# Will this change to a Trainium2 kernel pass its check?

The kernel runs 3 model parts in a row (glmedge, zamba, falcon3) on the 8 cores of one Trainium2 chip. It is written with Tile and Bass and kept as a source tree under src/, which a build step joins into one file. The check builds it, runs it in the instruction-level simulator with the race detector on, and compares the outputs with a reference. The source before the change passes.

## The change

~~~diff
--- a/src/common/vectors.py
+++ b/src/common/vectors.py
@@ -6,7 +6,7 @@
     ("cosn", "const", 5664, [128, 3, 32], BF16), ("sinn", "const", 5856, [128, 3, 32], BF16), ("xown", "state", 12288, [128, 3, 256], BF16),
 ]
 GM, ZA, GO, FA, COS, SIN, TAPS = 0, 2, 4, 8, 10, 11, 12
-SMALL = 16 * 16
+SMALL = 16 * 12
 def gain(k):
     k.sp.dma_start(out=k.t.gain[:], in_=k.ins["glmedge_g_a"].rearrange("(p k) -> p k", k=16)).then_inc(k.s.early, 16)
 def angles(k):
@@ -18,15 +18,17 @@
     put(t.xown[:], ins["glmedge_x"].rearrange("(b p) d -> p b d", p=128)[:, :, bass.ds(k.pid * 256, 256)])
     for row, n, name in ((GM, 2, "glmedge_g_m"), (ZA, 2, "zamba_g_a"), (GO, 4, "zamba_g_o"), (FA, 2, "falcon3_g_a")):
         put(t.rows[row:row + n, :], ins[name].rearrange("(m p) -> m p", p=128))
+    yield
     put(t.rows[COS:COS + 1, :], ins["falcon3_cos"][:, :])
     put(t.rows[SIN:SIN + 1, :], ins["falcon3_sin"][:, :])
     taps, pair = ins["zamba_taps"], k.pid // 2
-    for b in range(4):
-        put(t.rows[TAPS + 4 * b:TAPS + 4 * b + 4, :], taps[:, bass.ds(k.pid * 512 + b * 128, 128)])
-    put(t.rows[TAPS + 16:TAPS + 20, 0:64], taps[:, bass.ds(pair * 64 + 4096, 64)])
-    put(t.rows[TAPS + 16:TAPS + 20, 64:128], taps[:, bass.ds(pair * 64 + 4352, 64)])
+    put(t.rows[TAPS:TAPS + 16, :], taps[:, bass.ds(k.pid * 512, 512)].rearrange("j (b c) -> b j c", b=4))
+    pg = taps[:, 4096:4608].rearrange("j (i c) -> j i c", i=2)[:, :, bass.ds(pair * 64, 64)]
+    put(t.rows[TAPS + 16:TAPS + 20, :].rearrange("j (i c) -> j i c", i=2), pg)
+    yield
     for i, name in enumerate(("dt_bias", "a_log", "skip")):
         put(t.heads[:, i, :], ins["zamba_" + name][:].unsqueeze(0).to_broadcast([128, 8]))
+    yield
 def steps(k):
     k.sp.dma_start(out=k.t.wdt[:], in_=k.ins["zamba_w_dt"].rearrange("(k p) c -> p k c", p=128)).then_inc(k.s.steps, 16)
     return []
--- a/src/glmedge/ffn.py
+++ b/src/glmedge/ffn.py
@@ -9,7 +9,7 @@
     k.act.wait_ge(k.s.recv[exchange.X1][b], 16)
     norm.gathered(k, 3 + b, exchange.sums(k, exchange.X1, b), config.FEATURES, config.EPS)
 def spread(k, b):
-    k.pe.wait_ge(k.s.own_act, 2)
+    k.pe.wait_ge(k.s.ss_dve, 3)
     norm.spread(k, 3 + b, 5, 3 * b + 9)
 def project(k, f, up):
     s, (b, half) = k.s, STEPS[f]
--- a/src/glmedge/oproj.py
+++ b/src/glmedge/oproj.py
@@ -31,9 +31,9 @@
         k.act.wait_ge(s.ss_pe, 1)
     k.act.activation(_squares(k, b), t.x1[:, :, cols], AF.Square).then_inc(s.oproj_act, 1)
 def hand_over(k, b):
-    s, ps = k.s, k.bank[1][:, 384 + b:385 + b]
+    s, ps = k.s, k.bank[5][:, 448 + b:449 + b]
     if b == 0:
-        k.pe.wait_ge(s.att_mix, 3)
+        k.pe.wait_ge(s.own_act, 2)
     k.pe.wait_ge(s.oproj_act, b + 1)
     norm.partial(k, _squares(k, b), ps)
     norm.attach(k, b + 1, ps, k.t.m_x1[:, b, 256:])
--- a/src/glmedge/order.py
+++ b/src/glmedge/order.py
@@ -31,17 +31,20 @@
     attention.transpose(k, 0)
     qkv.project(k, 2, qkv.Q0)
     attention.mix(k, 0)
+    prep.own(k)
     attend(k, 1)
     qkv.project(k, 2, qkv.Q1)
     qkv.values(k, 2)
     attention.transpose(k, 1)
     qkv.rotate(k, 2)
     attention.mix(k, 1)
-    prep.own(k)
     attend(k, 2)
+    oproj.project(k, 0)
+    oproj.residual(k, 0)
     attention.transpose(k, 2)
+    oproj.hand_over(k, 0)
     attention.mix(k, 2)
-    for b in range(3):
+    for b in (1, 2):
         oproj.project(k, b)
         oproj.residual(k, b)
         oproj.hand_over(k, b)
--- a/src/schedule.py
+++ b/src/schedule.py
@@ -19,12 +19,13 @@
     prep.fetch(k, 1)
     stream.emit(k, [kv])
     prep.fetch(k, 2)
+    k.pid = k.sp.partition_id()
     stream.emit(k, [q])
     vectors.angles(k)
-    stream.emit(k, [o, gate])
-    k.pid = k.sp.partition_id()
-    vectors.load(k)
-    stream.emit(k, [up])
+    small = vectors.load(k)
+    for load in (o, gate, up):
+        stream.emit(k, [load])
+        next(small)
     for layer_loads in (zloads.pair, loads.late, vectors.steps, zloads.early, floads.keys, zloads.last, floads.loads, floads.last):
         stream.emit(k, layer_loads(k))
     k.act.preload_act_table_set(norm.TABLE)
~~~

## Review

The diff moves hand_over's partial sums from bank 1 column 384 to bank 5 column 448, replaces its att_mix wait by own_act, and interleaves output projection with attention in order.py. This look opens src/glmedge/oproj.py, which the diff edits: which tiles, banks and semaphores do project, residual and hand_over use?

~~~text
$ cat -n src/glmedge/oproj.py | sed -n '1,60p'
1	from src.common import exchange, matmul, norm, stream, vectors
2	from src.common.types import AF, OP
3	from src.glmedge import plan
4	def bank(k, b):
5	    return k.bank[3 - b % 2]
6	def _squares(k, b):
7	    return k.t.sq[:, b % 2]
8	def project(k, b):
9	    s, w = k.s, stream.view(k, plan.WO, 16, 256)
10	    if b == 0:
11	        k.pe.wait_ge(s.full[plan.WO], 32)
12	    k.pe.wait_ge(s.v_act, (2, 3, 3)[b])
13	    if b == 2:
14	        k.pe.wait_ge(s.oproj_dve, 3)
15	    k.pe.wait_ge(s.recv[exchange.MIX][b], 16)
16	    heads = exchange.place(k, exchange.MIX, b)
17	    for m in range(2):
18	        pairs = [(w[:, c, m * 128:(m + 1) * 128], heads[:, c // 2, c % 2 * 128:c % 2 * 128 + 128]) for c in range(16)]
19	        last = matmul.run(k, bank(k, b)[:, m * 128:(m + 1) * 128], pairs)
20	    last.then_inc(s.oproj_pe, 1)
21	def residual(k, b):
22	    t, s, cols, ps = k.t, k.s, slice(b * 128, (b + 1) * 128), bank(k, b)
23	    k.dve.wait_ge(s.own_pool, 2)
24	    k.dve.wait_ge(s.oproj_pe, b + 1)
25	    k.dve.tensor_tensor(out=t.x1[:, :, cols], in0=ps[:, 0:256].rearrange("p (m t) -> p m t", m=2), in1=t.xT[:, :, cols], op=OP.add).then_inc(s.oproj_dve, 1)
26	    for m in range(2):
27	        k.dve.scalar_tensor_tensor(out=t.m_x1[:, b, m * 128:(m + 1) * 128], in0=ps[:, m * 128:(m + 1) * 128], scalar=t.vec[:, vectors.GM + m:vectors.GM + m + 1],
28	                                   in1=t.xTg[:, m, cols], op0=OP.mult, op1=OP.add).then_inc(s.oproj_dve, 1)
29	    k.act.wait_ge(s.oproj_dve, 3 * b + 1)
30	    if b == 2:
31	        k.act.wait_ge(s.ss_pe, 1)
32	    k.act.activation(_squares(k, b), t.x1[:, :, cols], AF.Square).then_inc(s.oproj_act, 1)
33	def hand_over(k, b):
34	    s, ps = k.s, k.bank[1][:, 384 + b:385 + b]
35	    if b == 0:
36	        k.pe.wait_ge(s.att_mix, 3)
37	    k.pe.wait_ge(s.oproj_act, b + 1)
38	    norm.partial(k, _squares(k, b), ps)
39	    norm.attach(k, b + 1, ps, k.t.m_x1[:, b, 256:])
40	    k.pool.wait_ge(s.ss_dve, b + 1)
41	    exchange.send(k, exchange.X1, b, k.t.m_x1[:, b, :], s.sent)
42	def tell(k):
43	    k.pool.wait_ge(k.s.oproj_pe, 3)
44	    exchange.tell(k, 0, exchange.MIX)
~~~

oproj.py uses bank 3 for b=0 and 2, bank 2 for b=1; project waits on v_act, recv and oproj_dve, hand_over now on own_act and oproj_act. Since the diff moves project and residual of block 0 ahead of attention.transpose of block 2 and puts sums in bank 5, who else uses banks, att_mix, own_act, own_pool, v_act, ss_pe or ss_dve in src/glmedge?

~~~text
$ grep -rnE 'bank\[|bank\(|att_mix|own_act|own_pool|own_pe|own_dve|v_act|ss_pe|ss_dve' src/glmedge
src/glmedge/down.py:10:        k.pe.wait_ge(s.att_mix, 3)
src/glmedge/down.py:11:        k.pe.wait_ge(s.ss_dve, 3)
src/glmedge/down.py:16:    partial.groups(k, b, b, span, (0, 1, 2), weights, features, (s.down_pe, s.down_act, s.down_dve))
src/glmedge/down.py:18:        k.pool.wait_ge(s.down_act, 2 * b + 2)
src/glmedge/down.py:19:        k.pool.wait_ge(s.down_dve, 2 * b + 2)
src/glmedge/down.py:22:    t, s, cols, ps = k.t, k.s, slice(b * 128, (b + 1) * 128), k.bank[6 + b % 2]
src/glmedge/down.py:26:        k.pe.wait_ge(s.ss_dve, 4)
src/glmedge/down.py:34:    k.act.wait_ge(s.ss_pe, (2, 3, 4)[b])
src/glmedge/down.py:37:    s, ps = k.s, k.bank[6 + b % 2]
src/glmedge/down.py:43:    k.pool.wait_ge(s.ss_dve, 4 + b)
src/glmedge/down.py:50:    outputs.turn(k, 0, b, k.t.x2, k.bank[5][:])
src/glmedge/attention.py:11:        ps, u = k.bank[6 + h], 2 * b + h
src/glmedge/attention.py:22:        softmax.exponent(k, t.p[:, u, :n], k.bank[6 + u % 2][:, :n], t.stat[:, 1, u:u + 1], t.stat[:, 2, u:u + 1], config.SCALE).then_inc(s.att_act, 1)
src/glmedge/attention.py:29:    t, s, half = k.t, k.s, k.bank[0][:].bitcast(BF16)
src/glmedge/attention.py:40:    t, s, ps = k.t, k.s, k.bank[1]
src/glmedge/attention.py:41:    k.pe.wait_ge(s.v_act, b + 1)
src/glmedge/attention.py:42:    k.pe.wait_ge(s.att_mix, b)
src/glmedge/attention.py:49:    k.act.copy(t.m_mix[:, b, :], ps[:, 0:256]).then_inc(s.att_mix, 1)
src/glmedge/attention.py:50:    k.pool.wait_ge(s.att_mix, b + 1)
src/glmedge/ffn.py:12:    k.pe.wait_ge(k.s.own_act, 2)
src/glmedge/ffn.py:28:        last = matmul.run(k, k.bank[BANKS[f % 2][up]][:, j * 128:(j + 1) * 128], pairs)
src/glmedge/ffn.py:37:        k.dve.tensor_tensor(out=three(to[:, i]), in0=three(k.bank[BANKS[i][up]][:, 0:384]), in1=bc, op=OP.mult).then_inc(s.ffn_dve, 1)
src/glmedge/qkv.py:6:    t, s, ps = k.t, k.s, k.bank[2 + b % 2]
src/glmedge/qkv.py:13:            k.pe.wait_ge(s.v_act, 1)
src/glmedge/qkv.py:28:    k.act.copy(t.raw[:, b % 2], ps[:, 0:384].rearrange("p (i t) -> p i t", i=3)).then_inc(s.qkv_act, 1)
src/glmedge/qkv.py:30:    t, s, ps = k.t, k.s, k.bank[4]
src/glmedge/qkv.py:35:    k.pe.wait_ge(s.qkv_act, b + 1)
src/glmedge/qkv.py:38:    k.dve.wait_ge(s.qkv_act, b + 1)
src/glmedge/qkv.py:48:    k.act.activation(k.t.v[:, b, :], k.bank[2 + b % 2][:, 384:512], AF.Copy, scale=k.t.rs[:, b:b + 1]).then_inc(k.s.v_act, 1)
src/glmedge/prep.py:25:        n, half = 4 * b + g, k.bank[BANKS[g]][:].bitcast(BF16)
src/glmedge/prep.py:47:    t, s, half = k.t, k.s, k.bank[4][:].bitcast(BF16)
src/glmedge/prep.py:56:    t, s, half = k.t, k.s, k.bank[5][:].bitcast(BF16)
src/glmedge/prep.py:63:    k.act.copy(t.vec[:], half[:, 768:800]).then_inc(s.own_act, 1)
src/glmedge/prep.py:64:    k.act.copy(t.xT[:], half[:, 0:768].rearrange("p (m t) -> p m t", m=2)).then_inc(s.own_act, 1)
src/glmedge/prep.py:65:    k.pool.wait_ge(s.own_act, 2)
src/glmedge/prep.py:67:        k.pool.tensor_scalar(out=t.xTg[:, m, :], in0=t.xT[:, m, :], scalar1=t.vec[:, vectors.GM + m:vectors.GM + m + 1], scalar2=None, op0=OP.mult).then_inc(s.own_pool, 1)
src/glmedge/oproj.py:4:def bank(k, b):
src/glmedge/oproj.py:5:    return k.bank[3 - b % 2]
src/glmedge/oproj.py:12:    k.pe.wait_ge(s.v_act, (2, 3, 3)[b])
src/glmedge/oproj.py:19:        last = matmul.run(k, bank(k, b)[:, m * 128:(m + 1) * 128], pairs)
(46 lines in all)
~~~

oproj.py and the diff showed v_act, own_act and oproj_act among the guards, and the tile sq and bank 3 in play. From the order.py hunk of the diff, this look asks: what is the full emission order around attention.transpose, attention.mix, prep.own and the ffn calls, and what comes between them?

~~~text
$ cat -n src/glmedge/order.py | sed -n '1,75p'
1	from src.common import clock, norm
2	from src.glmedge import attention, down, ffn, oproj, prep, qkv
3	from src.zamba import prep as zprep
4	FRONT, REAR = (0, 1), (2, 3)
5	def emit(k):
6	    clock.keep(k, 24, 7)
7	    for b in range(2):
8	        prep.transpose(k, b)
9	        prep.statistics(k, b)
10	    qkv.project(k, 0, qkv.K)
11	    qkv.project(k, 0, qkv.V)
12	    prep.transpose(k, 2)
13	    prep.statistics(k, 2)
14	    qkv.project(k, 1, qkv.K)
15	    qkv.project(k, 1, qkv.V)
16	    qkv.project(k, 0, qkv.Q0)
17	    qkv.project(k, 0, qkv.Q1)
18	    prep.double(k)
19	    prep.turn_tables(k)
20	    norm.spread(k, 0, 5, 6, 3)
21	    prep.scale_tables(k)
22	    qkv.values(k, 0)
23	    qkv.project(k, 1, qkv.Q0)
24	    qkv.rotate(k, 0)
25	    qkv.project(k, 1, qkv.Q1)
26	    qkv.values(k, 1)
27	    qkv.project(k, 2, qkv.K)
28	    attend(k, 0)
29	    qkv.project(k, 2, qkv.V)
30	    qkv.rotate(k, 1)
31	    attention.transpose(k, 0)
32	    qkv.project(k, 2, qkv.Q0)
33	    attention.mix(k, 0)
34	    attend(k, 1)
35	    qkv.project(k, 2, qkv.Q1)
36	    qkv.values(k, 2)
37	    attention.transpose(k, 1)
38	    qkv.rotate(k, 2)
39	    attention.mix(k, 1)
40	    prep.own(k)
41	    attend(k, 2)
42	    attention.transpose(k, 2)
43	    attention.mix(k, 2)
44	    for b in range(3):
45	        oproj.project(k, b)
46	        oproj.residual(k, b)
47	        oproj.hand_over(k, b)
48	    oproj.tell(k)
49	    feed(k, 0)
50	    feed(k, 1)
51	    feed(k, 2)
52	    feed(k, 3)
53	    feed(k, 4)
54	    down.project(k, 0, FRONT + REAR)
55	    feed(k, 5)
56	    zprep.emit(k)
57	    down.project(k, 1, FRONT + REAR)
58	    down.add(k, 0)
59	    down.project(k, 2, (0,))
60	    down.hand_over(k, 0)
61	    down.project(k, 2, (1, 2, 3))
62	    down.add(k, 1)
63	def attend(k, b):
64	    attention.scores(k, b)
65	    attention.exponents(k, b)
66	    attention.divide(k, b)
67	def feed(k, f):
68	    if f < 3:
69	        ffn.statistics(k, f)
70	    for up in range(2):
71	        ffn.project(k, f, up)
72	    if f < 3:
73	        ffn.spread(k, f)
74	    ffn.activate(k, f)
~~~

The diff moves prep.own ahead of attend of block 1; order.py has it at line 40, before attend of block 2. Grep shows own builds in bank 5 columns 0 to 800 in BF16, and attention.py line 40 and qkv.py line 6 also hold PSUM. Hazards so far: bank 5 reuse, own's waits, bank 3 reuse, sq, DMA counts. What does prep.own wait on, and which other prep code touches bank 5?

~~~text
$ cat -n src/glmedge/prep.py | sed -n '1,68p'
1	from src.common import consts, norm, vectors
2	from src.common.types import AF, BF16, OP
3	from src.glmedge import config
4	BANKS = (0, 1, 6, 7)
5	def fetch(k, b):
6	    sem = (k.s.x0, k.s.x1, k.s.x2)[b]
7	    k.sp.dma_start(out=k.t.x[:, b, :], in_=k.ins["glmedge_x"][b * 128:(b + 1) * 128, :]).then_inc(sem, 16)
8	def gain(k):
9	    t, s = k.t, k.s
10	    k.dve.wait_ge(s.early, 16)
11	    k.dve.tensor_copy(t.gainf[:], t.gain[:]).then_inc(s.tab_dve, 1)
12	def double(k):
13	    t, s = k.t, k.s
14	    k.dve.wait_ge(s.angles, 32)
15	    for to, of in ((t.cosd, t.cosn), (t.sind, t.sinn)):
16	        k.dve.tensor_copy(to[:, :, 0:64].rearrange("p b (i two) -> p b i two", two=2), of[:].unsqueeze(3).to_broadcast([128, 3, 32, 2])).then_inc(s.tab_dve, 1)
17	def transpose(k, b):
18	    t, s = k.t, k.s
19	    chunks = t.x[:, b, :].rearrange("p (q k) -> p q k", k=16)
20	    if b == 0:
21	        k.pe.wait_ge(s.const_dve, consts.IDENT)
22	        k.dve.wait_ge(s.tab_dve, 1)
23	    k.pe.wait_ge((s.x0, s.x1, s.x2)[b], 16)
24	    for g in range(4):
25	        n, half = 4 * b + g, k.bank[BANKS[g]][:].bitcast(BF16)
26	        if n >= 4:
27	            k.pe.wait_ge(s.prep_dve, n - 3)
28	        for i in range(4):
29	            last = k.pe.transpose(half[:, i * 128:(i + 1) * 128], chunks[:, :, 4 * g + i], t.ident[:])
30	        last.then_inc(s.prep_pe, 1)
31	        k.dve.wait_ge(s.prep_pe, n + 1)
32	        k.dve.tensor_tensor(out=t.xg[:, 4 * g:4 * g + 4, b * 128:(b + 1) * 128], in0=half[:, 0:512].rearrange("p (i t) -> p i t", i=4),
33	                            in1=t.gainf[:, 4 * g:4 * g + 4].unsqueeze(2).to_broadcast([128, 4, 128]), op=OP.mult).then_inc(s.prep_dve, 1)
34	def statistics(k, b):
35	    k.act.wait_ge((k.s.x0, k.s.x1, k.s.x2)[b], 16)
36	    k.act.wait_ge(k.s.stat_act, b)
37	    k.act.activation(k.t.junk[:], k.t.x[:, b, :], AF.Square, accum_out=k.t.ss[:, b:b + 1]).then_inc(k.s.stat_act, 1)
38	    k.act.wait_ge(k.s.stat_act, b + 1)
39	    k.act.wait_ge(k.s.const_dve, consts.IDENT)
40	    norm.root(k, slice(b, b + 1), config.FEATURES, config.EPS, 2 * b)
41	def scale_tables(k):
42	    k.dve.wait_ge(k.s.tab_act, 1)
43	    k.dve.wait_ge(k.s.bc_act, 3)
44	    rows = k.t.bc[:, 0:3, :].rearrange("p b t -> p (b t)").unsqueeze(1).to_broadcast([128, 2, 384])
45	    k.dve.tensor_tensor(out=k.t.tables[:], in0=k.t.tables[:], in1=rows, op=OP.mult).then_inc(k.s.tab_dve, 1)
46	def turn_tables(k):
47	    t, s, half = k.t, k.s, k.bank[4][:].bitcast(BF16)
48	    k.pe.wait_ge(s.tab_dve, 3)
49	    for i, of in enumerate((t.cosd, t.sind)):
50	        for b in range(3):
51	            last = k.pe.transpose(half[:, (3 * i + b) * 128:(3 * i + b + 1) * 128], of[:, b, :], t.ident[:])
52	    last.then_inc(s.tab_pe, 1)
53	    k.act.wait_ge(s.tab_pe, 1)
54	    k.act.copy(t.tables[:].rearrange("p i (q b) -> p i b q", b=3), half[:, 0:768].rearrange("p (i b q) -> p i b q", i=2, b=3)).then_inc(s.tab_act, 1)
55	def own(k):
56	    t, s, half = k.t, k.s, k.bank[5][:].bitcast(BF16)
57	    k.pe.wait_ge(s.small, vectors.SMALL)
58	    for m in range(2):
59	        for b in range(3):
60	            k.pe.transpose(half[:, m * 384 + b * 128:m * 384 + (b + 1) * 128], t.xown[:, b, m * 128:(m + 1) * 128], t.ident[:])
61	    vectors.turn(k, half[:, 768:800])
62	    k.act.wait_ge(s.vec_pe, 1)
63	    k.act.copy(t.vec[:], half[:, 768:800]).then_inc(s.own_act, 1)
64	    k.act.copy(t.xT[:], half[:, 0:768].rearrange("p (m t) -> p m t", m=2)).then_inc(s.own_act, 1)
65	    k.pool.wait_ge(s.own_act, 2)
66	    for m in range(2):
67	        k.pool.tensor_scalar(out=t.xTg[:, m, :], in0=t.xT[:, m, :], scalar1=t.vec[:, vectors.GM + m:vectors.GM + m + 1], scalar2=None, op0=OP.mult).then_inc(s.own_pool, 1)
~~~

The diff puts hand_over of block 0 between attention.transpose and attention.mix of block 2, and the grep showed mix using bank 1 with v_act and att_mix waits. This look asks: which engines, banks, waits and sends do attention's functions issue, and does anything there depend on oproj or hand_over?

~~~text
$ cat -n src/glmedge/attention.py | sed -n '1,56p'
1	from src.common import consts, exchange, softmax
2	from src.common.types import BF16
3	from src.glmedge import config
4	def scores(k, b):
5	    t, s, n = k.t, k.s, (b + 1) * 128
6	    if b == 0:
7	        k.pe.wait_ge(s.const_pool, consts.MASKS)
8	        k.pe.wait_ge(s.prep_dve, 12)
9	    k.pe.wait_ge(s.qkv_dve, 3 * b + 3)
10	    for h in range(2):
11	        ps, u = k.bank[6 + h], 2 * b + h
12	        if b > 0:
13	            k.pe.wait_ge(s.att_act, u - 1)
14	        k.pe.matmul(ps[:, :n], t.rot[:, 1 + h, b * 128:(b + 1) * 128], t.rot[:, 0, :n], start=True, stop=False)
15	        k.pe.matmul(ps[:, n - 128:n], t.ident[:], t.mask[:], start=False, stop=True).then_inc(s.att_pe, 1)
16	def exponents(k, b):
17	    t, s, n, two = k.t, k.s, (b + 1) * 128, slice(2 * b, 2 * b + 2)
18	    k.dve.wait_ge(s.att_pe, 2 * b + 2)
19	    softmax.shift(k, k.psum[:, 6:8, 0:n], [t.stat[:, i, two] for i in range(4)], config.SCALE, s.att_max, 2 * b)
20	    k.act.wait_ge(s.att_max, 2 * b + 2)
21	    for u in (2 * b, 2 * b + 1):
22	        softmax.exponent(k, t.p[:, u, :n], k.bank[6 + u % 2][:, :n], t.stat[:, 1, u:u + 1], t.stat[:, 2, u:u + 1], config.SCALE).then_inc(s.att_act, 1)
23	def divide(k, b):
24	    t, s, n, two = k.t, k.s, (b + 1) * 128, slice(2 * b, 2 * b + 2)
25	    k.dve.wait_ge(s.att_act, 2 * b + 2)
26	    rows = [(t.p[:, u, :n], t.stat[:, 3, u:u + 1]) for u in (2 * b, 2 * b + 1)]
27	    softmax.divide(k, rows, [t.stat[:, i, two] for i in range(4)], s.att_dve, 3 * b)
28	def transpose(k, b):
29	    t, s, half = k.t, k.s, k.bank[0][:].bitcast(BF16)
30	    k.pe.wait_ge(s.prep_dve, 12)
31	    k.pe.wait_ge(s.att_pt, b)
32	    for h in range(2):
33	        k.pe.wait_ge(s.att_dve, 3 * b + h + 2)
34	        for r in range(b + 1):
35	            last = k.pe.transpose(half[:, h * 384 + r * 128:h * 384 + (r + 1) * 128], t.p[:, 2 * b + h, r * 128:(r + 1) * 128], t.ident[:])
36	    last.then_inc(s.att_tp, 1)
37	    k.act.wait_ge(s.att_tp, b + 1)
38	    k.act.copy(t.pT[:, :, 0:b + 1, b * 128:(b + 1) * 128], half[:, 0:768].rearrange("p (h r t) -> p h r t", h=2, r=3)[:, :, 0:b + 1, :]).then_inc(s.att_pt, 1)
39	def mix(k, b):
40	    t, s, ps = k.t, k.s, k.bank[1]
41	    k.pe.wait_ge(s.v_act, b + 1)
42	    k.pe.wait_ge(s.att_mix, b)
43	    k.pe.wait_ge(s.att_pt, b + 1)
44	    for h in range(2):
45	        for r in range(b + 1):
46	            last = k.pe.matmul(ps[:, h * 128:(h + 1) * 128], t.v[:, r, :], t.pT[:, h, r, b * 128:(b + 1) * 128], start=r == 0, stop=r == b)
47	    last.then_inc(s.att_pv, 1)
48	    k.act.wait_ge(s.att_pv, b + 1)
49	    k.act.copy(t.m_mix[:, b, :], ps[:, 0:256]).then_inc(s.att_mix, 1)
50	    k.pool.wait_ge(s.att_mix, b + 1)
51	    if b == 0:
52	        k.pool.wait_ge(s.entered, 16)
53	    exchange.send(k, exchange.MIX, b, t.m_mix[:, b, :], s.sent)
~~~

oproj.py lines 38 and 39 call norm.partial and norm.attach, and ffn.spread calls norm.spread with the arguments 3 + b, 5 and 3 * b + 9. This look opens the definitions by pattern: which PSUM columns, semaphores and engines do they touch, and what does the gathered part wait on?

~~~text
$ grep -rnE '.*' src/common/norm.py
1:from src.common.types import AF, F32
2:TABLE = "natural_log_exp_and_others"
3:PLAN = [
4:    ("ss", "state", 13824, [128, 12], F32), ("rs", "state", 13888, [128, 12], F32), ("eight", "state", 13952, [128, 8], F32),
5:    ("bc", "state", 9216, [128, 6, 128], F32),
6:]
7:def eps_tile(k, eps):
8:    return {1e-6: k.t.eps6, 1e-5: k.t.eps5}[eps]
9:def gathered(k, n, parts, width, eps):
10:    k.act.wait_ge(k.s.norm_act, 3 * n - 3)
11:    k.act.activation(k.t.eight[:], parts, AF.Copy, accum_out=k.t.ss[:, n:n + 1]).then_inc(k.s.norm_act, 1)
12:    root(k, slice(n, n + 1), width, eps, 3 * n - 2)
13:def root(k, cols, width, eps, before):
14:    t, s = k.t, k.s
15:    k.act.wait_ge(s.norm_act, before)
16:    k.act.activation(t.rs[:, cols], t.ss[:, cols], AF.Ln, bias=eps_tile(k, eps)[:], scale=1.0 / width).then_inc(s.norm_act, 1)
17:    k.act.wait_ge(s.norm_act, before + 1)
18:    k.act.activation(t.rs[:, cols], t.rs[:, cols], AF.Exp, scale=-0.5).then_inc(s.norm_act, 1)
19:def spread(k, n, bank, ready, count=1, first=0):
20:    t, s, ps = k.t, k.s, k.bank[bank][:, first:first + 128 * count]
21:    k.pe.wait_ge(s.norm_act, ready)
22:    k.pe.wait_ge(s.bc_act, n)
23:    for i in range(count):
24:        last = k.pe.matmul(ps[:, i * 128:(i + 1) * 128], t.rs[:, n + i:n + i + 1].to_broadcast([128, 128]), t.identf[:], start=True, stop=True)
25:    last.then_inc(s.norm_pe, count)
26:    k.act.wait_ge(s.norm_pe, n + count)
27:    k.act.copy(t.bc[:, n % 6:n % 6 + count, :], ps.rearrange("p (i t) -> p i t", i=count)).then_inc(s.bc_act, count)
28:def partial(k, squares, out, last=True):
29:    blocks = squares.shape[1]
30:    for m in range(blocks):
31:        ins = k.pe.matmul(out, squares[:, m, :], k.t.ones[:, 0:1], start=m == 0, stop=m == blocks - 1)
32:    if last:
33:        ins.then_inc(k.s.ss_pe, 1)
34:def attach(k, count, ps, message):
35:    k.dve.wait_ge(k.s.ss_pe, count)
36:    k.dve.tensor_copy(message.bitcast(F32), ps).then_inc(k.s.ss_dve, 1)
~~~

prep.own makes PE wait for the full small count, and order.py now puts it before qkv.project of Q1 for block 2; the diff puts the last small loads after the emission of up. Hazard: SP may wait on weights that PE has yet to consume. What does schedule.py issue on SP, in which order?

~~~text
$ cat -n src/schedule.py | sed -n '1,50p'
1	from src.common import consts, exchange, norm, outputs, stream, vectors
2	from src.common.kernel import Kernel
3	from src.glmedge import down, loads, prep
4	from src.glmedge import order as glmedge
5	from src.falcon3 import attend, final, keys, tokens
6	from src.falcon3 import loads as floads
7	from src.falcon3 import oproj as foproj
8	from src.falcon3 import qkv as fqkv
9	from src.zamba import conv, dt, gate, link, project, scan
10	from src.zamba import loads as zloads
11	from src.zamba import oproj as zoproj
12	from src.zamba import prep as zprep
13	FRONT, REAR = (0, 1), (2, 3)
14	def start(k):
15	    kv, q = loads.first(k)
16	    o, gate, up = loads.early(k)
17	    prep.fetch(k, 0)
18	    vectors.gain(k)
19	    prep.fetch(k, 1)
20	    stream.emit(k, [kv])
21	    prep.fetch(k, 2)
22	    stream.emit(k, [q])
23	    vectors.angles(k)
24	    stream.emit(k, [o, gate])
25	    k.pid = k.sp.partition_id()
26	    vectors.load(k)
27	    stream.emit(k, [up])
28	    for layer_loads in (zloads.pair, loads.late, vectors.steps, zloads.early, floads.keys, zloads.last, floads.loads, floads.last):
29	        stream.emit(k, layer_loads(k))
30	    k.act.preload_act_table_set(norm.TABLE)
31	    exchange.enter(k)
32	    consts.emit(k)
33	    prep.gain(k)
34	def zamba_front(k):
35	    project.statistics(k, 0)
36	    project.project(k, 0, 0)
37	    down.hand_over(k, 1)
38	    project.project(k, 0, 1)
39	    dt.project(k, 0)
40	    project.spread(k, 0)
41	    project.scale(k, 0)
42	    project.gate(k, 0, 0)
43	    down.add(k, 2)
44	    down.tell(k)
45	    project.gate(k, 0, 1)
46	    down.hand_over(k, 2)
47	    for b in range(2):
48	        down.store(k, b)
49	    project.statistics(k, 1)
50	    for part in range(2):
~~~

The schedule.py hunk calls stream.emit for o, gate and up in turn with the small loads. Before any deadlock can be judged, the waits inside the stream must be known: what does src/common/stream.py make SP wait for when a weight block reuses memory?

~~~text
$ grep -rnE '.*' src/common/stream.py
1:from src.common import exchange
2:from src.common.types import BF16
3:SLOTS, SLOT_BYTES, LATE = 12, 8192, 11
4:PLAN = [
5:    ("weights", "weights", 0, [128, LATE, SLOT_BYTES // 2], BF16),
6:    ("late", "gather", exchange.SPARE, [128, SLOT_BYTES // 2], BF16),
7:]
8:def view(k, slot, *dims):
9:    flat = k.t.weights[:, slot, :] if slot < LATE else k.t.late[:]
10:    n = 1
11:    for d in dims:
12:        n *= d
13:    names = " ".join(f"d{j}" for j in range(len(dims)))
14:    return flat[:, 0:n].rearrange(f"p ({names}) -> p {names}", **{f"d{j}": d for j, d in enumerate(dims)})
15:def area(k, slot, count, *dims):
16:    flat = k.t.weights[:, slot:slot + count, :].rearrange("p s c -> p (s c)")
17:    names = " ".join(f"d{j}" for j in range(len(dims)))
18:    return flat.rearrange(f"p ({names}) -> p {names}", **{f"d{j}": d for j, d in enumerate(dims)})
19:def emit(k, loads):
20:    for slot, free, parts in loads:
21:        if free is not None:
22:            k.sp.wait_ge(*free)
23:        assert len(parts) == 2
24:        for out, source in parts:
25:            k.sp.dma_start(out=out, in_=source).then_inc(k.s.full[slot], 16)
~~~

oproj.py imports plan from src.glmedge, and the diff lets x1, sq and m_x1 be written while attention tiles of block 2 are alive. What do the memory offsets of x1, sq, xT and xTg in src/glmedge/plan.py say of overlap with p, pT, v, rot or raw?

~~~text
$ grep -rnE '.*' src/glmedge/plan.py
1:from src.common.types import BF16, F32
2:PLAN = [
3:    ("x", "gather", 12384, [128, 3, 2048], BF16), ("xg", "gather", 24768, [128, 16, 384], BF16),
4:    ("xT", "state", 0, [128, 2, 384], BF16), ("xTg", "state", 1536, [128, 2, 384], F32), ("x1", "state", 4608, [128, 2, 384], F32),
5:    ("x2", "state", 7680, [128, 2, 384], BF16), ("hid", "message", 12928, [128, 6, 384], BF16),
6:    ("p", "keys", 0, [128, 6, 384], BF16), ("pT", "keys", 4608, [128, 2, 3, 384], BF16), ("junk", "keys", 9216, [128, 2048], BF16),
7:    ("cosd", "keys", 13312, [128, 3, 128], BF16), ("sind", "keys", 14080, [128, 3, 128], BF16), ("stat", "keys", 14848, [128, 4, 6], F32),
8:    ("tables", "scratch", 0, [128, 2, 384], F32), ("raw", "scratch", 3072, [128, 2, 3, 128], BF16),
9:    ("ra", "scratch", 5632, [128, 3, 128], F32), ("rb", "scratch", 7168, [128, 3, 128], F32), ("rot", "scratch", 8704, [128, 3, 384], BF16),
10:    ("v", "scratch", 11008, [128, 3, 128], BF16),
11:    ("gs", "scratch", 0, [128, 2, 384], F32), ("us", "scratch", 3072, [128, 2, 384], F32), ("silu", "scratch", 6144, [128, 2, 384], F32),
12:    ("sq", "scratch", 11776, [128, 2, 2, 128], BF16),
13:]
14:WKV, WQ, WO, WGU, WD = 0, 1, 2, (3, 6), (9, 10, 0)
15:FULL_WD = (32, 32, 64)
~~~

emit waits on SP wherever a load has a non-None free; the lines do not show free for o, gate and up. plan.py shows p, pT, v and rot outside sq's 11776 and x1's 4608. The diff also puts send X1 0 before send MIX 2: how do send and place in exchange count sent, and where lie m_mix and m_x1?

~~~text
$ cat -n src/common/exchange.py | sed -n '1,75p'
1	from src.common.types import BF16, F32, GROUPS, I32
2	MIX, X1, PART, X2, ZPART = range(5)
3	KIND = ("mix", "x1", "part", "x2", "zpart")
4	TO_EACH = (False, False, True, False, True)
5	WIDTH = (256, 258, 258, 258, 258)
6	BYTES = 3 * 3 * 8 * 258 * 2
7	SPARE = 12384
8	CREDITS = 2
9	PLAN = [
10	    ("g_mix", "gather", 0, [128, 3, 8, 256], BF16), ("g_x2", "gather", 0, [128, 3, 8, 258], BF16),
11	    ("g_x1", "gather", 12384, [128, 3, 8, 258], BF16), ("g_part", "gather", 24768, [128, 3, 8, 258], BF16),
12	    ("m_mix", "message", 0, [128, 3, 256], BF16), ("m_x1", "message", 1536, [128, 3, 258], BF16),
13	    ("m_x2", "message", 3104, [128, 3, 258], BF16), ("m_part", "message", 4672, [128, 2, 8, 258], BF16),
14	]
15	def place(k, kind, b):
16	    return (k.t.g_mix, k.t.g_x1, k.t.g_part, k.t.g_x2, k.t.g_part)[kind][:, b]
17	def sums(k, kind, b):
18	    return place(k, kind, b)[:, :, 256:258].bitcast(F32).rearrange("p r o -> p (r o)")
19	def enter(k):
20	    k.pool.remote_sem_update_broadcast(k.s.entered, k.s.told, bir_kernel_barrier=GROUPS)
21	def to_all(k, out, message, here, sent):
22	    k.pool.remote_dma_broadcast_einops(out.bitcast(I32), message.bitcast(I32), remote_sem=here, local_sem=sent, repeat="R p c -> S p R c")
23	def to_columns(k, out, message, here, sent):
24	    k.pool.remote_dma_broadcast_einops(out.bitcast(I32), message.bitcast(I32), remote_sem=here, local_sem=sent, repeat="R p c -> S p (R c)")
25	def to_each(k, out, message, here, sent):
26	    k.pool.remote_dma_broadcast_einops(out.bitcast(I32), message.bitcast(I32), remote_sem=here, local_sem=sent, rearrange="R p S c -> S p R c")
27	def send(k, kind, b, message, sent):
28	    out, here = place(k, kind, b)[:, :, 0:message.shape[-1]], k.s.recv[kind][b]
29	    if TO_EACH[kind]:
30	        to_each(k, out, message, here, sent)
31	    else:
32	        to_all(k, out, message, here, sent)
33	def tell(k, c, kind):
34	    k.pool.remote_sem_update_broadcast(k.s.credit[c], k.s.told, release=[place(k, kind, b) for b in range(3)])
~~~

schedule.py shows o, gate and up come from loads.early, and prep.own waits for small. This look asks: does any of these loads name a wait in its free field, who else waits on small or sent, and which banks does ffn's BANKS name, now that hand_over no longer waits on att_mix?

~~~text
$ grep -rnE 'def early|plan\.(WKV|WQ|WO|WGU)|s\.small|s\.sent|^BANKS|^STEPS|"(m_x1|m_mix|rows|heads)"|s\.vec_pe' src
src/schedule.py:159:    k.pool.wait_ge(s.sent, 16 * 11)
src/common/vectors.py:4:    ("rows", "const", 4864, [32, 128], BF16), ("vec", "const", 5120, [128, 32], F32), ("heads", "const", 5248, [128, 3, 8], BF16),
src/common/vectors.py:17:    put = lambda out, source: k.sp.dma_start(out=out, in_=source).then_inc(k.s.small, 16)
src/common/vectors.py:34:    k.pe.wait_ge(k.s.small, SMALL)
src/common/vectors.py:35:    k.pe.transpose(half, k.t.rows[:], k.t.ident[0:32, 0:32]).then_inc(k.s.vec_pe, 1)
src/common/exchange.py:12:    ("m_mix", "message", 0, [128, 3, 256], BF16), ("m_x1", "message", 1536, [128, 3, 258], BF16),
src/zamba/gate.py:21:        k.dve.wait_ge(s.sent, 16 * 9)
src/zamba/loads.py:14:def early(k):
src/glmedge/down.py:45:    exchange.send(k, exchange.X2, b, k.t.m_x2[:, b, :], s.sent)
src/glmedge/attention.py:53:    exchange.send(k, exchange.MIX, b, t.m_mix[:, b, :], s.sent)
src/glmedge/ffn.py:4:STEPS = ((0, 0), (1, 0), (2, 0), (0, 1), (1, 1), (2, 1))
src/glmedge/ffn.py:6:BANKS = ((4, 6), (7, 3))
src/glmedge/ffn.py:17:        k.pe.wait_ge(s.full[plan.WGU[half] + up], 32)
src/glmedge/ffn.py:25:    x, w = exchange.place(k, exchange.X1, b), stream.area(k, plan.WGU[half], 3, 2, 16, 384)
src/glmedge/loads.py:6:    to = stream.view(k, plan.WKV, 2, 16, 128)
src/glmedge/loads.py:7:    kv = (plan.WKV, None, [(to[:, i], _w(k, n).rearrange("(p k) c -> p k c", k=16)) for i, n in enumerate(("w_k", "w_v"))])
src/glmedge/loads.py:8:    to, of = stream.view(k, plan.WQ, 16, 256), _w(k, "w_q").rearrange("(p k) c -> p k c", k=16)
src/glmedge/loads.py:9:    return [kv, (plan.WQ, None, [(to[:, a:a + 8, :], of[:, a:a + 8, :]) for a in (0, 8)])]
src/glmedge/loads.py:16:def early(k):
src/glmedge/loads.py:17:    to, of = stream.view(k, plan.WO, 16, 256), _w(k, "w_o").rearrange("(k p) c -> p k c", p=128)
src/glmedge/loads.py:18:    return [(plan.WO, None, [(to[:, a:a + 8, :], of[:, a:a + 8, :]) for a in (0, 8)])] + _columns(k, plan.WGU[0], 0)
src/glmedge/loads.py:21:    out, of = _columns(k, plan.WGU[1], 1), _w(k, "w_down").rearrange("(j p) c -> p j c", p=128)
src/glmedge/qkv.py:7:    kv, q = stream.view(k, plan.WKV, 2, 16, 128), stream.view(k, plan.WQ, 16, 256)
src/glmedge/qkv.py:11:            k.pe.wait_ge(s.full[plan.WKV], 32)
src/glmedge/qkv.py:16:        k.pe.wait_ge(s.full[plan.WQ], 32)
src/glmedge/prep.py:4:BANKS = (0, 1, 6, 7)
src/glmedge/prep.py:57:    k.pe.wait_ge(s.small, vectors.SMALL)
src/glmedge/prep.py:62:    k.act.wait_ge(s.vec_pe, 1)
src/glmedge/oproj.py:9:    s, w = k.s, stream.view(k, plan.WO, 16, 256)
src/glmedge/oproj.py:11:        k.pe.wait_ge(s.full[plan.WO], 32)
src/glmedge/oproj.py:41:    exchange.send(k, exchange.X1, b, k.t.m_x1[:, b, :], s.sent)
src/falcon3/tokens.py:34:    exchange.to_each(k, t.xr[:], t.m_x3[:], s.x3_here, s.sent)
src/falcon3/final.py:2:BANKS = (0, 1, 2, 3)
src/falcon3/oproj.py:17:    exchange.to_all(k, t.fin[:], t.part[:], s.fin_here, s.sent)
~~~

BANKS names 4, 6, 7 and 3; the load of o names no wait in its free field, and gate and up come from _columns, whose free field these lines did not show; sent is awaited at totals of 9 and 11 sends. A hazard left is the taps DMA of vectors.py, [16, 128] from a [4, 4, 128] view. How does the library compare DMA shapes?

~~~text
$ grep -rnE 'def dma_start\b|(assert|if|!=|==) .*(out|dst)[a-z_]*\.(shape|size|num|nel|ap).*(in_|src)[a-z_]*\.(shape|size|num|nel|ap)|DMA.*(shape|element count|num_elem)' lib/concourse
(library or docs, not printed)
~~~

The last look did not show the DMA shape rule. That point stays open, as does the free field in _columns. The question left for the check is whether the reordered projection and the bank 5 sums hold.

## Verdict

1. The change moves prep.own before attend 1, puts oproj block 0 around attention.transpose 2, moves the sums to bank 5 and merges small loads.
2. Bank 5: own fills BF16 columns 0 to 800, which are F32 columns 0 to 400 (prep.py 56-64); the sums use 448 to 450. hand_over waits for own_act 2. norm.spread's earlier copy is covered by bc_act 3 in scale_tables, ahead of the DVE work behind qkv_dve 3, likely in rotate.
3. Bank 1: att_mix 3 is no longer awaited by hand_over, but ffn's BANKS are 4, 6, 7, 3, and down.py 10 waits for it.
4. Bank 3: project 0 waits for v_act 2, after block 1's copies on ACT. ffn.spread's ss_dve 3 follows residual 2's reads on DVE, before feed 1 writes bank 3.
5. Memory: sq at 11776 starts where v ends (11008 + 768). g_x1 lies over x, yet X1 0 needs MIX 0 from the peers, whose scores waited for prep_dve 12.
6. Order: recv MIX 0 depends on mix 0, issued earlier; PE, ACT, DVE and Pool keep one order, so no cycle appears.
7. SMALL: 1 + 4 + 2 + 2 + 3 = 12 DMAs, matching 16 * 12.
8. Open: the [16, 128] against [4, 4, 128] DMA, and _columns' free field, likely None. Weighed as minor, so the kernel likely passes.

Forecast: passes.

## The check

~~~text
tile_stack_glmedge_zamba_falcon3.py: 46 modules, 1608 lines
Relative error of output 0 in the simulator: 4.443e-03
Relative error of output 1 in the simulator: 6.790e-03
Relative error of output 2 in the simulator: 7.849e-03
1 passed
~~~

## What the pass rests on

The check passed, which does not say why. From the diff, the wait on ss_dve 3 in ffn.spread is the new guard for bank 5, and likely for the bank 3 that BANKS names. Which other waits stand ahead of PE's writes to these banks in ffn.py, so that removing this one would leave them unordered?

~~~text
$ cat -n src/glmedge/ffn.py | sed -n '1,50p'
1	from src.common import exchange, matmul, norm, stream
2	from src.common.types import AF, OP
3	from src.glmedge import config, plan
4	STEPS = ((0, 0), (1, 0), (2, 0), (0, 1), (1, 1), (2, 1))
5	READY = (12, 15, 18)
6	BANKS = ((4, 6), (7, 3))
7	def statistics(k, b):
8	    k.act.preload_act_table_set(norm.TABLE)
9	    k.act.wait_ge(k.s.recv[exchange.X1][b], 16)
10	    norm.gathered(k, 3 + b, exchange.sums(k, exchange.X1, b), config.FEATURES, config.EPS)
11	def spread(k, b):
12	    k.pe.wait_ge(k.s.ss_dve, 3)
13	    norm.spread(k, 3 + b, 5, 3 * b + 9)
14	def project(k, f, up):
15	    s, (b, half) = k.s, STEPS[f]
16	    if f in (0, 3):
17	        k.pe.wait_ge(s.full[plan.WGU[half] + up], 32)
18	    if f == 0:
19	        k.pe.wait_ge(s.att_act, 6)
20	    elif f == 1:
21	        k.pe.wait_ge(s.oproj_dve, 9)
22	    else:
23	        k.pe.wait_ge(s.ffn_dve, 3 * f - 5 + up)
24	    k.pe.wait_ge(s.recv[exchange.X1][b], 16)
25	    x, w = exchange.place(k, exchange.X1, b), stream.area(k, plan.WGU[half], 3, 2, 16, 384)
26	    for j in range(3):
27	        pairs = [(w[:, up, c, j * 128:(j + 1) * 128], x[:, c // 2, c % 2 * 128:c % 2 * 128 + 128]) for c in range(16)]
28	        last = matmul.run(k, k.bank[BANKS[f % 2][up]][:, j * 128:(j + 1) * 128], pairs)
29	    last.then_inc(s.ffn_pe, 1)
30	def activate(k, f):
31	    t, s, i, (b, half) = k.t, k.s, f % 2, STEPS[f]
32	    three = lambda a: a.rearrange("p (j t) -> p j t", j=3)
33	    bc = t.bc[:, 3 + b, :].unsqueeze(1).to_broadcast([128, 3, 128])
34	    k.dve.wait_ge(s.bc_act, 4 + b)
35	    for up, to in ((0, t.gs), (1, t.us)):
36	        k.dve.wait_ge(s.ffn_pe, 2 * f + up + 1)
37	        k.dve.tensor_tensor(out=three(to[:, i]), in0=three(k.bank[BANKS[i][up]][:, 0:384]), in1=bc, op=OP.mult).then_inc(s.ffn_dve, 1)
38	    k.act.wait_ge(s.ffn_dve, 3 * f + 1)
39	    k.act.activation(t.silu[:, i], t.gs[:, i], AF.Silu).then_inc(s.ffn_act, 1)
40	    k.dve.wait_ge(s.ffn_act, f + 1)
41	    k.dve.wait_ge(s.ffn_dve, 3 * f + 2)
42	    k.dve.tensor_tensor(out=t.hid[:, 3 * half:3 * half + 3, b * 128:(b + 1) * 128], in0=three(t.silu[:, i]), in1=three(t.us[:, i]), op=OP.mult).then_inc(s.ffn_dve, 1)
~~~

The diff moves the sums from bank 1, which attention.mix still writes, to bank 5, which norm.spread writes; the columns differ in both cases, so the matter turns on granularity. What do the pages in docs say about PE writing a PSUM bank while another engine reads other columns of it?

~~~text
$ grep -rnE '[Ss]ame (PSUM )?bank|whole bank|bank.*(race|collision|conflict|concurren|granular)|(race|collision|conflict|granular).*bank' docs
(library or docs, not printed)
~~~

ffn.py line 21 makes PE wait for oproj_dve 9 before feed 1 writes bank 3, so ss_dve 3 is not the sole guard there. docs/trainium-docs/memories/02-psum.md line 206 says that the detector judges accesses of two engines that nothing orders by PSUM bank and quadrant, not by bytes. The question is whether bank 5 is what keeps attach of block 0 clear of mix of block 2.

hand_over of block 0 now stands between transpose and mix of block 2. Bank 5 keeps the sum that attach reads on DVE out of bank 1, where mix 2 writes on PE. attention.mix waits for v_act 3, att_mix 2 and att_pt 3, none of which follows that DVE read. With the sums back in bank 1 at column 384, PE can write the bank while DVE reads it, although the bytes differ, so the race detector should report a conflict on the bank.

~~~diff
--- a/src/glmedge/oproj.py
+++ b/src/glmedge/oproj.py
@@ -31,7 +31,7 @@
         k.act.wait_ge(s.ss_pe, 1)
     k.act.activation(_squares(k, b), t.x1[:, :, cols], AF.Square).then_inc(s.oproj_act, 1)
 def hand_over(k, b):
-    s, ps = k.s, k.bank[5][:, 448 + b:449 + b]
+    s, ps = k.s, k.bank[1][:, 384 + b:385 + b]
     if b == 0:
         k.pe.wait_ge(s.own_act, 2)
     k.pe.wait_ge(s.oproj_act, b + 1)
~~~

The build should succeed and the run should end in a data race: likely a PsumBankConflict on bank 1 between the tensor_copy of norm.attach for block 0 on DVE and the matmuls of attention.mix for block 2 on PE.

~~~text
tile_stack_glmedge_zamba_falcon3.py: 46 modules, 1608 lines
E   concourse.bass_interp.WorkerRaceCondition: Worker process crashed during simulation: 1 (exit code 1), 2 (exit code 1), 3 (exit code 1), 4 (exit code 1), 5 (exit code 1), 6 (exit code 1), 7 (exit code 1), 8 (exit code 1)
E   Worker 1 raised bass_rust.PsumBankConflict: PSUM bank conflict (core 0): PE WRITE(psum) and the earlier DVE READ(psum) both use PSUM bank 1, partitions 0-31, and nothing orders them: the earlier instruction is DVE instruction #56 and engine PE is only synchronized with DVE instructions through #53. Two engines may not access one 2048-byte PSUM bank within the same 32-partition quadrant at the same time, reads included and whether or not their bytes overlap (here partitions 0-127 on DVE and 0-127 on PE): the bank is one single-ported RAM per partition and the hardware does not arbitrate. On trn2 the NEFF runs to completion and NRT reports TRAINIUM_NC_ERROR_TYPE_PSUM_COLLISION (NRT_EXEC_COMPLETED_WITH_ERR, code 1004), a colliding read can return corrupted data and a colliding Activation or DVE write is mostly dropped; measured for every pairing of a PE write, an Activation read or write and a DVE read or write in one block, clean across quadrants and across banks. Order the two with a semaphore wait, or put them on different banks. (neuron-cc's scheduler fences such pairs, in a pas
E   Prior Instruction I-917 : DVE TensorCopy wait:S[ss_pe]>=1 out=[dt.float32@timed_kernel/m_x1_123_set+128:[[387, 128], [1, 1]]] in=[dt.float32@psum_set+896:[[4096, 128], [1, 1]]]  update:S[ss_dve]++1 layer=timed_kernel
E   Current Instruction I-923 :  PE Matmult wait:S[att_pt]>=3 out=[dt.float32@psum_set+512:[[4096, 128], [1, 128]]] in=[dt.bfloat16@timed_kernel/pT_137_set+256:[[2304, 128], [1, 128]], dt.bfloat16@timed_kernel/v_147_set:[[384, 128], [1, 128]]] start_tensor_calc=True stop_tensor_calc=False tile_size=(128, 128) tile_position=(0, 0)  layer=timed_kernel
E   Prior READ AP: PhysicalAccessPattern(ap=[[4096, 128], [1, 1]], offset=896, dtype=dt.float32, dynamic_ap_info=None, memref='psum', memsetref='psum_set', shape_register=None, bass_ap=None)
E   Current WRITE AP: PhysicalAccessPattern(ap=[[4096, 128], [1, 128]], offset=512, dtype=dt.float32, dynamic_ap_info=None, memref='psum', memsetref='psum_set', shape_register=None, bass_ap=None)
E   Prior Instruction Traceback:
E     File "test_sim_stack_glmedge_zamba_falcon3.py", line 1161, in test_tile_stack_glmedge_zamba_falcon3
E       _rtest()
E     File "test_sim_stack_glmedge_zamba_falcon3.py", line 867, in test_tile_stack_glmedge_zamba_falcon3
E       _ret = tile_stack_glmedge_zamba_falcon3_kernel(tc, ins, outs)
E     File "src/main.py:16, in tile_stack_glmedge_zamba_falcon3_kernel
E       schedule__run(tc, ins, outs)
E     File "src/schedule.py:147, in schedule__run
E       glmedge_order__emit(k)
E     File "src/glmedge/order.py:45, in glmedge_order__emit
E       glmedge_oproj__hand_over(k, 0)
E     File "src/glmedge/oproj.py:39, in glmedge_oproj__hand_over
E       common_norm__attach(k, b + 1, ps, k.t.m_x1[:, b, 256:])
E     File "src/common/norm.py:36, in common_norm__attach
E       k.dve.tensor_copy(message.bitcast(common_types__F32), ps).then_inc(k.s.ss_dve, 1)
E   Current Instruction Traceback:
E     File "test_sim_stack_glmedge_zamba_falcon3.py", line 1161, in test_tile_stack_glmedge_zamba_falcon3
E       _rtest()
E     File "test_sim_stack_glmedge_zamba_falcon3.py", line 867, in test_tile_stack_glmedge_zamba_falcon3
E       _ret = tile_stack_glmedge_zamba_falcon3_kernel(tc, ins, outs)
E     File "src/main.py:16, in tile_stack_glmedge_zamba_falcon3_kernel
E       schedule__run(tc, ins, outs)
E     File "src/schedule.py:147, in schedule__run
E       glmedge_order__emit(k)
E     File "src/glmedge/order.py:46, in glmedge_order__emit
E       glmedge_attention__mix(k, 2)
E     File "src/glmedge/attention.py:46, in glmedge_attention__mix
E       last = k.pe.matmul(ps[:, h * 128:(h + 1) * 128], t.v[:, r, :], t.pT[:, h, r, b * 128:(b + 1) * 128], start=r == 0, stop=r == b)
E   (The other workers' errors are in this exception's `raised`, and on stderr.)
1 failed
~~~

## Why

In src/glmedge/order.py the change issues oproj.hand_over of block 0 before attention.mix of block 2. norm.attach then reads block 0's sum on DVE, and none of mix 2's waits orders its PE writes to bank 1 after that read. The changed src/glmedge/oproj.py holds the sums in bank 5, and the check passed. With only that line back at bank 1, worker 1 reported PsumBankConflict between attach's TensorCopy and mix 2's Matmult, though their columns differ. The runs do not isolate the ss_dve 3 wait in ffn.spread, the earlier prep.own or the merged small loads. Here, sums in bank 1 held when hand_over came after mix 2 and waited for att_mix 3, sums in bank 5 held with block 0's hand_over before mix 2, and bank 1 with that earlier hand_over failed.

Read before the verdict: src/glmedge/oproj.py:1-60, src/glmedge/order.py:1-75, src/glmedge/prep.py:1-68, src/glmedge/attention.py:1-56, src/schedule.py:1-50, src/common/exchange.py:1-75.
